# Will this change to a Trainium2 kernel pass its check?

The kernel runs 3 model parts in a row (persimmon, moonl, qwen317) on the 8 cores of one Trainium2 chip. It is written with Tile and Bass and kept as a source tree under src/, which a build step joins into one file. The check builds it, runs it in the instruction-level simulator with the race detector on, and compares the outputs with a reference. The source before the change passes.

## The change

~~~diff
--- a/src/common/consts.py
+++ b/src/common/consts.py
@@ -3,7 +3,7 @@
 from src.common.types import ALU, BF, CORES, F32, MASKED, OWN, P
 ROWS = [("persimmon_g_a", 16), ("persimmon_b_a", 16)]
 LATER = [("moonl_g_a", 12)]
-BLOCKS = [("persimmon_g_m", 16), ("persimmon_b_m", 16), ("persimmon_b_up", 8), ("moonl_g_c", 3), ("moonl_g_m", 12), ("qwen317_g_a", 16)]
+BLOCKS = [("persimmon_g_m", 16), ("persimmon_b_m", 16), ("moonl_g_c", 3), ("moonl_g_m", 12), ("qwen317_g_a", 16)]
 DOWN = ("persimmon_b_down", 16)
 COLS = sum(n for _, n in ROWS + LATER + BLOCKS)
 class Consts:
@@ -12,6 +12,7 @@
         self.mask = ctx.tile("mask", [P, P], BF)
         self.ones = ctx.tile("ones", [P, P], BF)
         self.pick = ctx.tile("pick", [P, OWN], BF)
+        self.kind = ctx.tile("kind", [P, 32], F32)
         self.pick_i = ctx.tile("pick_i", [P, 6, 6 * OWN], BF)
         self.vec, self.at, n = ctx.tile("vec", [P, COLS], F32), {}, 0
         for name, count in ROWS + LATER + BLOCKS:
@@ -34,6 +35,9 @@
         g = ctx.nc.gpsimd
         g.memset(self.mask[:], 0.0)
         g.affine_select(self.mask[:], self.mask[:], pattern=[[-1, P]], compare_op=ALU.is_ge, fill=MASKED, base=0, channel_multiplier=1)
+        g.memset(self.kind[:], 0.0)
+        for n in range(4):
+            g.affine_select(self.kind[:], self.kind[:], pattern=[[-1, 32]], compare_op=ALU.not_equal, fill=1.0, base=-32 * n, channel_multiplier=1)
     def picks(self, ctx, behind):
         g = ctx.nc.gpsimd
         ops = [g.memset(self.pick[:], 0.0)]
@@ -54,7 +58,7 @@
     def later(self, ctx):
         nc, count = ctx.nc, sum(n for _, n in BLOCKS)
         nc.vector.tensor_copy(self.cols(*LATER[0]), self.raw[:])
-        turned = ctx.mem.bank("vecT", [P, count + DOWN[1]], BF, 7)
+        turned = ctx.mem.bank("vecT", [P, count + DOWN[1]], BF, 5)
         nc.tensor.transpose(turned[:], self.rows[:], self.ident[: count + DOWN[1], : count + DOWN[1]])
         nc.vector.tensor_copy(self.vec[:, COLS - count :], turned[:, :count])
         nc.vector.tensor_copy(self.b_down[:], turned[:, count:])
--- a/src/common/places.py
+++ b/src/common/places.py
@@ -9,6 +9,8 @@
     "source": _const(9248, 96), "vec_rows": _const(1632, 256), "vec_raw": _const(1888, 32), "vec_down": _const(1920, 64), "pick_i": _const(2848, 1152),
     "stats": (160 / 1024, *((2144 + 160 * i) / 1024 for i in range(4))),
     "rows": _const(4000, 4096),
+    "b_up_row": _const(4000, 2048), "gb": _const(6048, 1024), "products": (0.5, 7072 / 1024, 7584 / 1024), "kind": _const(1984, 128), "rank": _const(2112, 32),
+    "b_up_kinds": _const(16800, 64), "root_kinds": _const(16864, 32),
     "x_own": _const(8096, 4096),
     "q_raw": _const(8096, 1024), "q_raw_row": _const(9472, 1024), "own_row": _const(9120, 64), "head": _const(9184, 32), "head_block": _const(9216, 32),
     "table": _const(12192, 3072), "swing": _const(15264, 1536),
@@ -28,7 +30,8 @@
     "cs": (0.375, A + 46), "gain_swap": (0.125, A + 46.375), "gains": (0.25, A + 46.5), "gain_row": (0.25, A + 46.75),
     "shift": (1 / 32, A + 56.5 - 1 / 32), "minus_mean": (1 / 32, A + 46.75), "unit": (0.1875, A + 46.5), "shift_row": (0.75, W + 126.5),
     "sq2": (3, A + 51), "x1_hi": (3, A + 56.5), "x1_lo": (3, A + 32), "mean2": (0.375, A + 45), "root2": (0.375, A + 45.375),
-    "x1": (8, A + 24), "h2": (3, A + 36), "h2_all": (9, A, A + 3, A + 9, A + 15),
+    "rank_values": (0.375, A + 45.75), "rank_rounded": (0.1875, A + 46.125), "rank_all": (1.5, A + 36), "root_col": (1 / 32, A + 55.75, A + 55.75 + 1 / 32),
+    "x1": (8, A + 24), "h2": (3.1875, A + 24), "h2_all": (6, A, A + 6, A + 12, A + 18),
     "hid": (12, A + 39), "relu": (1.5, A + 51, A + 52.5, A + 54), "y0": (4, A + 51),
     "part": (6, A + 56, A + 32), "arrived": (6, *(A + 6 * a for a in range(4))),
 }
--- a/src/persimmon/attention.py
+++ b/src/persimmon/attention.py
@@ -3,7 +3,7 @@
 from src.common.arena import Banks
 from src.common.types import BF, CORES, ENGINES, F32, P
 from src.persimmon import config as c
-from src.persimmon import heads, ln1, oproj, qkv, start
+from src.persimmon import heads, ln1, ln2, oproj, qkv, start
 BEHIND, AHEAD = 2, 2
 def scores(ctx, plan, i, h, ring):
     nc, n = ctx.nc, 128 * (i + 1)
@@ -23,7 +23,7 @@
         for h, pT in heads:
             lo = 64 * (h % 2)
             ctx.nc.tensor.matmul(out[lo : lo + 64, :], plan.v[:, k, 64 * h : 64 * h + 64], pT[:, k, :], start=k == 0, stop=k == i)
-def run(ctx, plan, begin_next):
+def run(ctx, plan, late, begin_next):
     nc = ctx.nc
     plan.qT, plan.kT = ctx.tile("qT", [P, c.MY_HEADS, c.TOKENS], BF), ctx.tile("kT", [P, c.PAIRS, c.TOKENS], BF)
     nc.vector.memset(plan.qT[:], 0.0)
@@ -70,6 +70,9 @@
                     turns.dve_norm()
                 elif i == c.TILES - 3 and h == 0:
                     minus = oproj.shift(ctx, plan)
+                    late()
+                elif i == c.TILES - 3 and h == 1:
+                    ln2.kinds(ctx, plan)
                 softmax.exp(ctx, p[:, :n], s[:, :n], one)
                 if project:
                     if h == 2:
@@ -98,7 +101,7 @@
         for on in ("act", "dve"):
             turn_next(ps_t2, on)
             mix_next("dve")
-        for begin in begin_next:
+        for begin in [*begin_next, *ln2.products(ctx, plan, 7)]:
             begin()
         warm.pe(ctx, 2, plan.w_o[0][:, 0, :])
 
--- a/src/persimmon/down.py
+++ b/src/persimmon/down.py
@@ -24,7 +24,7 @@
     nc, n, cols = ctx.nc, c.MY_TOKENS, slice(512 * a, 512 * a + 512)
     y = ring.next([n, 512], F32)
     sums.groups(ctx, y, lambda i: plan.arrived[a][:, i, :], range(c.TILES), False)
-    nc.vector.tensor_tensor(plan.y[:, cols], y[:], plan.x1[:, cols], ALU.add)
+    nc.vector.scalar_tensor_tensor(plan.y[:, cols], y[:], plan.scale[:], plan.x1[:, cols], ALU.mult, ALU.add)
 def run(ctx, plan, done, after):
     plan.sent, plan.arrived = [], [ctx.tile("arrived", [P, c.TILES, 512], BF) for _ in range(CHUNKS)]
     plan.y = ctx.tile("y0", [c.MY_TOKENS, c.WIDTH], BF)
--- a/src/persimmon/ln2.py
+++ b/src/persimmon/ln2.py
@@ -1,19 +1,50 @@
-from src.common import evac, norms, warm
+from src.common import evac
 from src.common.arena import Banks
-from src.common.exchange import gather_chunks
-from src.common.types import ACT, ALU, BF, ENGINES, F32, P
+from src.common.exchange import Exchange
+from src.common.types import ACT, ALU, AX, BF, CORES, ENGINES, F32, P
 from src.persimmon import config as c
 from src.persimmon import oproj
 from src.persimmon.oproj import PARTS
-CHUNKS = (2, 4, 4, 6)
+CHUNK = 4
+RANK = 32
+FOURTH = c.MY_HIDDEN // 4
+def kinds(ctx, plan):
+    nc, kind = ctx.nc, ctx.const.kind
+    plan.rank = ctx.tile("rank", [P, 4], F32)
+    for n, (of, negate) in enumerate(((slice(0, 3), False), (slice(3, 6), True), (slice(1, 6, 3), True), (slice(2, 6, 3), True))):
+        nc.vector.tensor_reduce(plan.rank[:, n : n + 1], kind[:, of], axis=AX.X, op=ALU.add, negate=negate)
+    plan.gb = ctx.tile("gb", [P, c.KT, RANK], BF)
+    nc.vector.memset(plan.gb[:], 0.0)
+    for n, name in enumerate(("persimmon_b_m", "persimmon_g_m")):
+        nc.vector.tensor_copy(plan.gb[:, :, 3 * n : 3 * n + 3], ctx.const.cols(name, c.KT).unsqueeze(2).broadcast_to([P, c.KT, 3]))
+    plan.b_up_kinds, plan.root_kinds = ctx.tile("b_up_kinds", [1, RANK], BF), ctx.tile("root_kinds", [P, 1], BF)
+    nc.vector.memset(plan.b_up_kinds[:], 0.0)
+    nc.vector.memset(plan.b_up_kinds[:, 0:3], 1.0)
+    nc.vector.tensor_tensor(plan.root_kinds[:], kind[:, 0:1], kind[:, 1:2], ALU.add)
+def products(ctx, plan, bank):
+    nc, ps = ctx.nc, ctx.mem.bank("products", [P, FOURTH], F32, bank)
+    rows = lambda a: slice(RANK * a, RANK * a + RANK)
+    def blocks(lo, hi):
+        for k in range(lo, hi):
+            for a in range(4):
+                cols = slice(FOURTH * (a % 2), FOURTH * (a % 2) + FOURTH)
+                nc.tensor.matmul(ps[rows(a), :], plan.gb[:, k, :], plan.w_up[a // 2][:, k, cols], start=k == 0, stop=False)
+    def finish():
+        for a in range(4):
+            nc.tensor.matmul(ps[rows(a), :], plan.b_up_kinds[:], plan.b_up[:, FOURTH * a : FOURTH * a + FOURTH], start=False, stop=True)
+        rounded, plan.products = (ctx.tile("products", [P, FOURTH], BF) for _ in range(2))
+        nc.vector.tensor_copy(rounded[:], ps[:])
+        nc.vector.scalar_tensor_tensor(plan.products[:], rounded[:], plan.rank[:, 3:4], ps[:], ALU.mult, ALU.add)
+    return [lambda: blocks(0, c.KT), finish]
 def run(ctx, plan):
     nc, n, ps, last = ctx.nc, c.MY_TOKENS, plan.x1_ps, len(PARTS) - 1
-    own, sq, hi, lo = (ctx.tile(name, [P, c.KT, n], BF) for name in ("h2", "sq2", "x1_hi", "x1_lo"))
-    plan.x1_halves = hi, lo
+    own, sq, hi, lo = (ctx.tile(name, [P, count, n], BF) for name, count in (("h2", c.KT + 1), ("sq2", c.KT), ("x1_hi", c.KT), ("x1_lo", c.KT)))
+    plan.x1_halves, plan.ranks = (hi, lo), own[:, c.KT, :]
     mean, root = ctx.tile("mean2", [P, n], F32), ctx.tile("root2", [P, n], F32)
     sums = [ctx.mem.bank("sum2", [P, n], F32, bank) for bank in (4, 5)]
     part = lambda tile, b: tile[:, slice(*PARTS[b]), :]
-    wide = lambda row, count: row[:].unsqueeze(1).broadcast_to([P, count, n])
+    chunks = [(lo, lo + CHUNK, ctx.tile("h2_all", [P, CORES, CHUNK * n], BF)) for lo in range(0, c.KT, CHUNK)]
+    plan.ranks_all = ctx.tile("rank_all", [P, CORES, n], BF)
     def add_up(b):
         for total, values in zip(sums, (hi, sq)):
             for m in range(*PARTS[b]):
@@ -22,37 +53,43 @@
         for m in range(*PARTS[b]):
             nc.vector.scalar_tensor_tensor(lo[:, m, :], ps[b][:, m - PARTS[b][0], :], ctx.const.b_down[:, m : m + 1], hi[:, m, :],
                                            ALU.add, ALU.subtract)
-    def scale(first, last):
-        nc.vector.tensor_tensor(own[:, first:last, :], own[:, first:last, :], wide(root, last - first), ALU.mult)
-        for m in range(first, last):
-            evac.affine(ctx, own[:, m, :], own[:, m, :], ctx.const.col("persimmon_g_m", m), ctx.const.col("persimmon_b_m", m))
-    with ctx.tc.manual_schedule(engines=ENGINES):
+    with Exchange(ctx, [tile[:] for _, _, tile in chunks] + [plan.ranks_all[:]], "ln2") as ex, ctx.tc.manual_schedule(engines=ENGINES):
+        waiting = list(chunks)
         for b in range(len(PARTS)):
             oproj.bank(ctx, plan, b)
             nc.vector.tensor_copy(part(hi, b), ps[b][:])
+            for m in range(*PARTS[b]):
+                evac.copy(ctx, own[:, m, :], hi[:, m, :], ctx.const.col("persimmon_g_m", m), on="act" if m % 2 else "dve")
             nc.scalar.activation(part(sq, b), part(hi, b), ACT.Square)
             if b:
                 add_up(b - 1)
-            if b < last - 1:
+            if waiting[0][1] == PARTS[b][1]:
+                first, behind, tile = waiting.pop(0)
+                ex.gather(tile[:], own[:, first:behind, :].rearrange("p k t -> p (k t)"))
+            if b < last:
                 rest(b)
         add_up(last)
-        warm.pe(ctx, 18, plan.w_up[0][:, 0, :])
         nc.scalar.mul(mean[:], sums[0][:], 1.0 / c.WIDTH)
         nc.vector.tensor_tensor(root[:], mean[:], mean[:], ALU.mult)
         nc.vector.scalar_tensor_tensor(root[:], sums[1][:], 1.0 / c.WIDTH, root[:], ALU.mult, ALU.subtract)
-        norms.inverse_root(ctx, root[:], root[:], c.EPS)
-        done = 0
-        for b, (first, behind) in enumerate(PARTS):
-            nc.vector.tensor_tensor(part(own, b), ps[b][:], wide(mean, behind - first), ALU.subtract)
-            for end in (2, 6, 10, c.KT):
-                if done < end <= behind:
-                    scale(done, end)
-                    done = end
-        rest(last - 1)
+        nc.scalar.activation(root[:], root[:], ACT.Ln, bias=ctx.const.eps[c.EPS][:])
+        nc.scalar.activation(root[:], root[:], ACT.Exp, scale=0.5)
+        values, rounded = ctx.tile("rank_values", [P, n], F32), ctx.tile("rank_rounded", [P, n], BF)
+        nc.vector.tensor_scalar_mul(values[:], mean[:], plan.rank[:, 1:2])
+        nc.vector.scalar_tensor_tensor(values[:], root[:], plan.rank[:, 0:1], values[:], ALU.mult, ALU.add)
+        nc.vector.tensor_copy(rounded[:], values[:])
+        nc.vector.scalar_tensor_tensor(plan.ranks, rounded[:], plan.rank[:, 2:3], values[:], ALU.mult, ALU.add)
         rest(last)
-        plan.hg, plan.hg_arrived = gather_chunks(ctx, "ln2", "h2_all", own[:].rearrange("p k t -> p (k t)"), n, CHUNKS)
+        plan.hg_arrived = ex.gather(plan.ranks_all[:], plan.ranks)
+        plan.hg = chunks
 def residual(ctx, plan):
-    nc, n, ring = ctx.nc, c.MY_TOKENS, Banks(ctx, "x1", [6, 7, 4, 5])
+    nc, n, ring = ctx.nc, c.MY_TOKENS, Banks(ctx, "x1", [6, 4, 5, 7])
+    roots, plan.scale = ctx.mem.bank("root", [n, 1], F32, 7), ctx.tile("root_col", [n, 1], F32)
+    nc.tensor.matmul(roots[:], plan.ranks[0:RANK, :], plan.root_kinds[0:RANK, :], start=True, stop=True)
+    square = ctx.tile("root_col", [n, 1], F32)
+    nc.vector.tensor_copy(plan.scale[:], roots[:])
+    nc.vector.tensor_tensor(square[:], plan.scale[:], plan.scale[:], ALU.mult)
+    nc.vector.reciprocal(plan.scale[:], square[:])
     plan.x1 = ctx.tile("x1", [n, c.WIDTH], F32)
     for a in range(c.WIDTH // 512):
         rows = ring.next([n, 512], F32)
--- a/src/persimmon/loads.py
+++ b/src/persimmon/loads.py
@@ -32,6 +32,9 @@
     plan.b_qkv = ctx.tile("b_qkv", [1, 3, c.MY_COLS], BF)
     for n, name in enumerate("qkv"):
         small(ctx, plan.b_qkv[:, n, :], ctx.ins[f"persimmon_b_{name}"].unsqueeze(0), "gpsimd")
+def bias_up(ctx, plan):
+    plan.b_up = ctx.tile("b_up_row", [1, c.MY_HIDDEN], BF)
+    small(ctx, plan.b_up[:], ctx.ins["persimmon_b_up"].unsqueeze(0), "gpsimd")
 def columns(ctx, weight, name, shape, count, order):
     tiles = []
     for a in range(count):
--- a/src/persimmon/up.py
+++ b/src/persimmon/up.py
@@ -2,6 +2,7 @@
 from src.common.pipeline import Pipeline
 from src.common.types import ACT, ALU, BF, CORES, F32, OWN, P
 from src.persimmon import config as c
+from src.persimmon import ln2
 GROUPS = ((0, 1, 2), (3,), (4,), (5,), (6,), (7,))
 RING, RELUS = 6, 3
 def run(ctx, plan):
@@ -24,18 +25,20 @@
                 for m, half, y in ys:
                     for k in range(lo, hi):
                         w = plan.w_up[m // 4][:, k, 128 * (m % 4) : 128 * (m % 4) + 128]
-                        last = nc.tensor.matmul(y[:], w, h4[:, 4 * half : 4 * half + 4, k - lo, :], start=k == 0, stop=k == c.KT - 1)
-                    if hi == c.KT:
-                        _square(ctx, plan, s, m, half, y, s.add("full", last), relus)
-        s.finish([*plan.w_up, *(h for _, _, h in plan.hg)], "full")
-        s.finish([ctx.const.vec, *banks], "act")
+                        nc.tensor.matmul(y[:], w, h4[:, 4 * half : 4 * half + 4, k - lo, :], start=k == 0, stop=False)
+            for m, half, y in ys:
+                rows, cols = slice(ln2.RANK * (m // 2), ln2.RANK * (m // 2) + ln2.RANK), slice(128 * (m % 2), 128 * (m % 2) + 128)
+                last = nc.tensor.matmul(y[:], plan.products[rows, cols], plan.ranks_all[rows, 4 * half : 4 * half + 4, :], start=False, stop=True)
+                _square(ctx, plan, s, m, half, y, s.add("full", last), relus)
+        s.finish([*plan.w_up, plan.products, plan.ranks_all, *(h for _, _, h in plan.hg)], "full")
+        s.finish(banks, "act")
         s.finish([plan.hid, *relus], "dve")
 def _square(ctx, plan, s, m, half, y, full, relus):
     nc, done = ctx.nc, s.count["act"]
     r = relus[done % RELUS]
     s.wait("act", "full", full)
     s.wait("act", "dve", done - RELUS + 1)
-    ready = s.add("act", nc.scalar.activation(r[:], y[:], ACT.Relu, bias=ctx.const.col("persimmon_b_up", m), scale=1.0))
+    ready = s.add("act", nc.scalar.activation(r[:], y[:], ACT.Relu))
     out = plan.hid[:, m, :, 4 * half : 4 * half + 4, :].rearrange("p i r j -> p r i j")
     r4 = r[:].rearrange("p r (i j) -> p r i j", j=OWN)
     s.wait("dve", "act", ready)
--- a/src/schedule.py
+++ b/src/schedule.py
@@ -29,12 +29,14 @@
     loads.biases(ctx, plan)
     loads.own_rows(ctx, plan)
     ctx.const.load_later(ctx)
+    loads.bias_up(ctx, plan)
     loads.o(ctx, plan)
-    attention.run(ctx, plan, oproj.begin(ctx, plan))
-    loads.up(ctx, plan)
+    def late():
+        loads.up(ctx, plan)
+        ctx.const.later(ctx)
+    attention.run(ctx, plan, late, oproj.begin(ctx, plan))
     loads.down(ctx, plan)
     ctx.stage()
-    ctx.const.later(ctx)
     oproj.receive(ctx, plan)
     ln2.run(ctx, plan)
     ctx.stream.hold(plan.hg_arrived)
~~~

## Review

The change moves LayerNorm 2 scaling behind the up projection and adds new tiles in places.py. Which offsets do the new tiles of the change share with tiles already placed in src/common/places.py?

~~~text
$ cat -n src/common/places.py | sed -n '1,57p'
1	SBUF_KB = 207.5
2	W, A = 16.5, 145.0
3	def _const(byte, size):
4	    return (size / 1024, byte / 1024)
5	CONST = {
6	    "ident": _const(0, 256), "mask": _const(256, 256), "ones": _const(512, 256), "pick": _const(768, 32),
7	    "first_rows": _const(8096, 4096),
8	    "vec": _const(800, 480), "eps": (32 / 1024, 1280 / 1024, 1312 / 1024), "own16": _const(1344, 32), "own": _const(1376, 192),
9	    "source": _const(9248, 96), "vec_rows": _const(1632, 256), "vec_raw": _const(1888, 32), "vec_down": _const(1920, 64), "pick_i": _const(2848, 1152),
10	    "stats": (160 / 1024, *((2144 + 160 * i) / 1024 for i in range(4))),
11	    "rows": _const(4000, 4096),
12	    "x_own": _const(8096, 4096),
13	    "q_raw": _const(8096, 1024), "q_raw_row": _const(9472, 1024), "own_row": _const(9120, 64), "head": _const(9184, 32), "head_block": _const(9216, 32),
14	    "table": _const(12192, 3072), "swing": _const(15264, 1536),
15	    "m_turn_k": _const(12192, 512), "m_turn_q": _const(12704, 512), "m_cs": _const(13216, 256),
16	    "spread": _const(7840, 256), "q_table": _const(13472, 2048), "of_batch": _const(15520, 1024),
17	}
18	PERSIMMON = {
19	    "w_qk_in": (4, *(W + 24 + 4 * n for n in range(4))), "w_v_in": (4, W + 40, W + 44), "w_qkv": (24, W),
20	    "w_o": (16, *(W + 24 + 16 * a for a in range(4))),
21	    "w_up": (16, *(W + 88.5 + 16 * m for m in range(2))),
22	    "w_down": (8, W, W + 8, W + 16, W + 120.5),
23	    "h": (24, A), "b_qkv": (1.5, A + 59.5), "bias": (1.5, W + 124.5), "moments": (1 / 32, 1568 / 1024, 1600 / 1024, 2784 / 1024, 2816 / 1024), "b_col": (1, A + 57),
24	    "x_half": (2, W + 88.5, W + 90.5), "x": (4, *(W + 92.5 + 4 * i for i in range(5))), "n1": (4, *(W + 112.5 + 4 * i for i in range(3))),
25	    "qT": (6, A + 24), "kT": (3, A + 30), "v": (3, A + 33), "sq": (2, A + 36), "qn": (2, A + 38, A + 40), "turned": (1, A + 42, A + 43),
26	    "tmp": (2, A + 44), "p": (1.5, A + 47, A + 48.5, A + 50), "pT": (1.5, A + 51.5, A + 53, A + 54.5),
27	    "one": (1 / 32, *(A + 56 + i / 32 for i in range(15))), "mix_out": (3, A + 56.5), "mix_in": (3, A + 59.5),
28	    "cs": (0.375, A + 46), "gain_swap": (0.125, A + 46.375), "gains": (0.25, A + 46.5), "gain_row": (0.25, A + 46.75),
29	    "shift": (1 / 32, A + 56.5 - 1 / 32), "minus_mean": (1 / 32, A + 46.75), "unit": (0.1875, A + 46.5), "shift_row": (0.75, W + 126.5),
30	    "sq2": (3, A + 51), "x1_hi": (3, A + 56.5), "x1_lo": (3, A + 32), "mean2": (0.375, A + 45), "root2": (0.375, A + 45.375),
31	    "x1": (8, A + 24), "h2": (3, A + 36), "h2_all": (9, A, A + 3, A + 9, A + 15),
32	    "hid": (12, A + 39), "relu": (1.5, A + 51, A + 52.5, A + 54), "y0": (4, A + 51),
33	    "part": (6, A + 56, A + 32), "arrived": (6, *(A + 6 * a for a in range(4))),
34	}
35	MOONL = {
36	    "m_w_q": (54, W + 24), "m_w_kv": (10.5, W + 78),
37	    "m_w_lift": (18, W + 88.5), "m_w_kT": (9, W + 106.5),
38	    "m_w_o": (12, W, W + 12, A + 39),
39	    "m_w_gu": (24, W + 24), "m_w_down": (12, W + 48),
40	    "m_n1": (3, W + 115.5), "m_h": (2, W + 118.5), "m_lat_own": (1, W + 120.5), "m_lat": (5, A), "m_latT": (5, A + 5),
41	    "m_qT": (2, A + 10), "m_rot": (1.5, A + 12), "m_t1": (3, A + 13.5), "m_t2": (3, W + 121.5), "m_rotT": (1, W + 124.5),
42	    "m_qL": (5.75, A + 32), "m_p": (1.25, A + 56, A + 57.25, A + 58.5), "m_pT": (2, A + 18, A + 20), "m_mixL": (5.75, A + 24),
43	    "m_mixT": (2, A + 30), "m_one": (1 / 32, *(A + 55 + i / 32 for i in range(16))), "m_sq": (1, A + 38),
44	    "m_x3": (6, A + 32), "m_h3": (2, A), "m_sqT": (2, A + 2), "m_x3_hi": (2, A + 4), "m_x3_lo": (2, A + 6), "m_root": (0.5, A + 8), "m_h3_all": (7.5, W + 88.5, W + 91, W + 96),
45	    "m_hid": (5, A + 44), "m_hid_last": (0.125, A + 15), "m_th": (1.25, A + 10, A + 11.25), "m_gate": (1.25, A + 12.5, A + 13.75),
46	    "m_part": (3, W + 103.5, W + 88.5, A + 55, A + 58, W + 91.5), "m_arrived": (3, A, A + 3, A + 6, A + 16, A + 19), "m_y1": (3, W + 116),
47	}
48	QWEN = {
49	    "k_past": (4, A + 10, W + 106.5, W + 84, W + 110.5), "v_past": (16, W),
50	    "q_kT": (8, W + 16, A + 24), "q_w_qkv": (16, W + 60), "q_w_o": (8, W + 76),
51	    "q_x_own": (0.75, A + 9.25), "q_mine": (1 / 32, A + 9), "q_xT_own": (0.375, W + 119), "q_xT": _const(4000, 3072), "q_yT": (0.375, W + 119.5),
52	    "q_sqT": (3, W + 121), "q_h": (1, W + 31), "q_halves": (1, W + 32), "q_part": (1, W + 35), "q_arrived": (4, A + 39), "q_y2": (1, W + 44), "q_one": (0.125, W + 45),
53	    "q_qk": (1, W + 45.125), "q_u": (1, W + 46.125), "q_t": (1, W + 28), "q_sq2": (1, W + 29), "q_qkv": (0.75, W + 30),
54	    "q_qm": (1, A + 10), "q_p": (1, A + 11), "q_pT": (1, A + 12), "q_dot": (0.5, A + 13), "q_fresh": (0.0625, A + 13.5),
55	    "q_mix": (0.1875, A + 13.625),
56	}
57	PLACES = CONST | PERSIMMON | MOONL | QWEN
~~~

The change inserts late, ln2.kinds and ln2.products into src/persimmon/attention.py. Which PSUM banks and tiles are live at those points?

~~~text
$ cat -n src/persimmon/attention.py | sed -n '1,80p'
1	from concourse import mybir
2	from src.common import evac, softmax, turn, warm
3	from src.common.arena import Banks
4	from src.common.types import BF, CORES, ENGINES, F32, P
5	from src.persimmon import config as c
6	from src.persimmon import heads, ln1, oproj, qkv, start
7	BEHIND, AHEAD = 2, 2
8	def scores(ctx, plan, i, h, ring):
9	    nc, n = ctx.nc, 128 * (i + 1)
10	    s = ring.next([P, max(n, 512)], F32)
11	    for a in range(0, n, 512):
12	        b = min(a + 512, n)
13	        nc.tensor.matmul(s[:, a:b], plan.qT[:, h, 128 * i : 128 * i + 128], plan.kT[:, h // 2, a:b], start=True, stop=b < n)
14	    nc.tensor.matmul(s[:, n - 128 : n], ctx.const.ident[:], ctx.const.mask[:], start=False, stop=True)
15	    return s
16	def turn_p(ctx, i, p, ps_t, on="act"):
17	    ps, pT = ps_t.next([P, c.TILES, P], BF), ctx.tile("pT", [P, c.TILES, P], BF)
18	    turn.blocks(ctx, ps, p, 0, i + 1)
19	    evac.copy(ctx, pT[:, : i + 1, :], ps[:, : i + 1, :], on=on)
20	    return pT
21	def mix(ctx, plan, i, heads, out):
22	    for k in range(i + 1):
23	        for h, pT in heads:
24	            lo = 64 * (h % 2)
25	            ctx.nc.tensor.matmul(out[lo : lo + 64, :], plan.v[:, k, 64 * h : 64 * h + 64], pT[:, k, :], start=k == 0, stop=k == i)
26	def run(ctx, plan, begin_next):
27	    nc = ctx.nc
28	    plan.qT, plan.kT = ctx.tile("qT", [P, c.MY_HEADS, c.TOKENS], BF), ctx.tile("kT", [P, c.PAIRS, c.TOKENS], BF)
29	    nc.vector.memset(plan.qT[:], 0.0)
30	    plan.v = ctx.tile("v", [P, c.TILES, c.MY_COLS], BF)
31	    plan.send = ctx.tile("mix_out", [P, CORES, c.PAIRS, c.TILES, 16], BF)
32	    plan.h = ctx.tile("h", [P, c.KT, c.TOKENS], BF)
33	    ps_qk, ps_v, ps_t, ps_m = (Banks(ctx, name, [bank]) for name, bank in (("qk", 0), ("v", 1), ("turn", 6), ("mix", 7)))
34	    ps_t2 = Banks(ctx, "turn", [0, 6])
35	    one_bank, two_banks, ps_ln = Banks(ctx, "s", [2, 3, 4]), Banks(ctx, "s2", [2, 4]), Banks(ctx, "ln1", [5])
36	    waiting, turned_p, pending = [], [], []
37	    def scale_next():
38	        if pending:
39	            softmax.scale(ctx, *pending.pop())
40	    def turn_next(ring, on="act"):
41	        i, h, p = waiting.pop(0)
42	        turned_p.append((i, h, turn_p(ctx, i, p, ring, on)))
43	    def mix_next(on):
44	        (i, h, first), (_, _, second) = turned_p.pop(0), turned_p.pop(0)
45	        out = ps_m.next([P, P], F32)
46	        mix(ctx, plan, i, ((h, first), (h + 1, second)), out)
47	        evac.copy(ctx, plan.send[:, :, h // 2, i, :], out[:].rearrange("p (s j) -> p s j", j=16), on=on)
48	    with ctx.tc.manual_schedule(engines=ENGINES | {mybir.EngineType.Pool}):
49	        turned = start.run(ctx, plan)
50	        for i in range(c.TILES):
51	            project = qkv.Project(ctx, plan, i + AHEAD, ps_qk, ps_v) if i + AHEAD < c.TILES else None
52	            stats = ln1.Moments(ctx, plan, i + AHEAD + 1) if i + AHEAD + 1 < c.TILES else None
53	            turns = heads.Turn(ctx, plan, project) if project else None
54	            for h in range(c.MY_HEADS):
55	                n, p, one = 128 * (i + 1), ctx.tile("p", [P, c.TOKENS], BF), ctx.tile("one", [P, 4], F32)
56	                s = scores(ctx, plan, i, h, one_bank if n <= 512 else two_banks)
57	                if not project and len(turned_p) > 1:
58	                    mix_next("dve")
59	                if len(waiting) >= BEHIND:
60	                    turn_next(ps_t if project else ps_t2)
61	                waiting.append((i, h, p))
62	                softmax.top(ctx, s[:, :n], one)
63	                scale_next()
64	                pending.append((p[:, :n], one))
65	                if stats and h < 2:
66	                    stats.take(2 * h, 2 * h + 2)
67	                elif stats and h == 2:
68	                    normed = ln1.rows(ctx, plan, i + AHEAD + 1, moments)
69	                elif project and h == 3:
70	                    turns.dve_norm()
71	                elif i == c.TILES - 3 and h == 0:
72	                    minus = oproj.shift(ctx, plan)
73	                softmax.exp(ctx, p[:, :n], s[:, :n], one)
74	                if project:
75	                    if h == 2:
76	                        turns.act_square()
77	                    project.quarter(h)
78	                if h == 2:
79	                    if project:
80	                        turns.dve_sum()
~~~

The diff changes the LayerNorm 2 file, and PARTS steers its gathers. How does the old src/persimmon/ln2.py order its work, and what does residual use?

~~~text
$ cat -n src/persimmon/ln2.py | sed -n '1,62p'
1	from src.common import evac, norms, warm
2	from src.common.arena import Banks
3	from src.common.exchange import gather_chunks
4	from src.common.types import ACT, ALU, BF, ENGINES, F32, P
5	from src.persimmon import config as c
6	from src.persimmon import oproj
7	from src.persimmon.oproj import PARTS
8	CHUNKS = (2, 4, 4, 6)
9	def run(ctx, plan):
10	    nc, n, ps, last = ctx.nc, c.MY_TOKENS, plan.x1_ps, len(PARTS) - 1
11	    own, sq, hi, lo = (ctx.tile(name, [P, c.KT, n], BF) for name in ("h2", "sq2", "x1_hi", "x1_lo"))
12	    plan.x1_halves = hi, lo
13	    mean, root = ctx.tile("mean2", [P, n], F32), ctx.tile("root2", [P, n], F32)
14	    sums = [ctx.mem.bank("sum2", [P, n], F32, bank) for bank in (4, 5)]
15	    part = lambda tile, b: tile[:, slice(*PARTS[b]), :]
16	    wide = lambda row, count: row[:].unsqueeze(1).broadcast_to([P, count, n])
17	    def add_up(b):
18	        for total, values in zip(sums, (hi, sq)):
19	            for m in range(*PARTS[b]):
20	                nc.tensor.matmul(total[:], ctx.const.ones[:], values[:, m, :], start=m == 0, stop=m == c.KT - 1)
21	    def rest(b):
22	        for m in range(*PARTS[b]):
23	            nc.vector.scalar_tensor_tensor(lo[:, m, :], ps[b][:, m - PARTS[b][0], :], ctx.const.b_down[:, m : m + 1], hi[:, m, :],
24	                                           ALU.add, ALU.subtract)
25	    def scale(first, last):
26	        nc.vector.tensor_tensor(own[:, first:last, :], own[:, first:last, :], wide(root, last - first), ALU.mult)
27	        for m in range(first, last):
28	            evac.affine(ctx, own[:, m, :], own[:, m, :], ctx.const.col("persimmon_g_m", m), ctx.const.col("persimmon_b_m", m))
29	    with ctx.tc.manual_schedule(engines=ENGINES):
30	        for b in range(len(PARTS)):
31	            oproj.bank(ctx, plan, b)
32	            nc.vector.tensor_copy(part(hi, b), ps[b][:])
33	            nc.scalar.activation(part(sq, b), part(hi, b), ACT.Square)
34	            if b:
35	                add_up(b - 1)
36	            if b < last - 1:
37	                rest(b)
38	        add_up(last)
39	        warm.pe(ctx, 18, plan.w_up[0][:, 0, :])
40	        nc.scalar.mul(mean[:], sums[0][:], 1.0 / c.WIDTH)
41	        nc.vector.tensor_tensor(root[:], mean[:], mean[:], ALU.mult)
42	        nc.vector.scalar_tensor_tensor(root[:], sums[1][:], 1.0 / c.WIDTH, root[:], ALU.mult, ALU.subtract)
43	        norms.inverse_root(ctx, root[:], root[:], c.EPS)
44	        done = 0
45	        for b, (first, behind) in enumerate(PARTS):
46	            nc.vector.tensor_tensor(part(own, b), ps[b][:], wide(mean, behind - first), ALU.subtract)
47	            for end in (2, 6, 10, c.KT):
48	                if done < end <= behind:
49	                    scale(done, end)
50	                    done = end
51	        rest(last - 1)
52	        rest(last)
53	        plan.hg, plan.hg_arrived = gather_chunks(ctx, "ln2", "h2_all", own[:].rearrange("p k t -> p (k t)"), n, CHUNKS)
54	def residual(ctx, plan):
55	    nc, n, ring = ctx.nc, c.MY_TOKENS, Banks(ctx, "x1", [6, 7, 4, 5])
56	    plan.x1 = ctx.tile("x1", [n, c.WIDTH], F32)
57	    for a in range(c.WIDTH // 512):
58	        rows = ring.next([n, 512], F32)
59	        for m in range(4):
60	            for k, half in enumerate(plan.x1_halves):
61	                nc.tensor.matmul(rows[:, 128 * m : 128 * m + 128], half[:, 4 * a + m, :], ctx.const.ident[:], start=k == 0, stop=k == 1)
62	        nc.scalar.activation(plan.x1[:, 512 * a : 512 * a + 512], rows[:], ACT.Identity, bias=plan.shift[:, 1:2])
~~~

The diff replaces gather_chunks by the class Exchange from src/common/exchange.py. How does Exchange count arrivals, which semaphores does it use, and what does gather return?

~~~text
$ cat -n src/common/exchange.py | sed -n '1,80p'
1	from concourse import mybir
2	from concourse.replica_groups import get_cc_xor_peer_info
3	from src.common import order
4	from src.common.types import BF, CORES, GROUP, OWN, P
5	class Exchange:
6	    def __init__(self, ctx, outs, stream):
7	        self.ctx = ctx
8	        self.block = ctx.tc.collective(replica_groups=GROUP, shared_outs=outs, sems=len(outs), stream=stream)
9	    def __enter__(self):
10	        self.handle, self.sent = self.block.__enter__(), 0
11	        return self
12	    def __exit__(self, *error):
13	        return self.block.__exit__(*error)
14	    def _send(self, out, in_, **pattern):
15	        cc, sem = self.handle, self.handle.sems[self.sent]
16	        self.sent += 1
17	        inc = cc.remote_dma_broadcast_einops(out, in_, remote_sem=sem, **pattern)
18	        self.trigger = cc.last_trigger
19	        return cc.wait_inc(sem, inc, acquire=[out])
20	    def gather(self, out, in_, pattern="R p f -> S p R f", **sizes):
21	        return self._send(out, in_, repeat=pattern, sizes=sizes or None)
22	    def scatter(self, out, in_, pattern="R p S f -> S p R f", **sizes):
23	        return self._send(out, in_, rearrange=pattern, sizes=sizes or None)
24	def gather(ctx, stream, out, in_, pattern="R p f -> S p R f", **sizes):
25	    with Exchange(ctx, [out], stream) as ex:
26	        wait = ex.gather(out, in_, pattern, **sizes)
27	    ctx.trigger = ex.trigger
28	    return wait
29	def scatter(ctx, stream, out, in_, pattern="R p S f -> S p R f", **sizes):
30	    with Exchange(ctx, [out], stream) as ex:
31	        wait = ex.scatter(out, in_, pattern, **sizes)
32	    ctx.trigger = ex.trigger
33	    return wait
34	def gather_chunks(ctx, stream, place, own, n, counts):
35	    cuts = [sum(counts[:k]) for k in range(len(counts) + 1)]
36	    chunks = [(lo, hi, ctx.tile(place, [P, CORES, (hi - lo) * n], BF)) for lo, hi in zip(cuts, cuts[1:])]
37	    with Exchange(ctx, [tile[:] for _, _, tile in chunks], stream) as ex:
38	        for lo, hi, tile in chunks:
39	            last = ex.gather(tile[:], own[:, lo * n : hi * n])
40	    return chunks, last
41	def to_rank0(ctx, stream, pieces, wholes, own=lambda: None, then=lambda: None, engines=(mybir.EngineType.Pool, mybir.EngineType.SP)):
42	    tc = ctx.tc
43	    with tc.collective(replica_groups=GROUP, shared_outs=wholes, sems=1, stream=stream) as cc:
44	        (got,) = cc.sems
45	        for arm in tc.SwitchCoreId(list(engines), n=128):
46	            rank = arm.logical % CORES
47	            if rank:
48	                peer = get_cc_xor_peer_info(arm.logical, rank)
49	                for slot, mine in pieces:
50	                    cc.remote_dma(slot(rank), mine, remote_sem=got, pid=peer.peer_pid, routing_id=peer.peer_routing_id,
51	                                  dma_engine_mask=peer.peer_dma_mask)
52	            else:
53	                total = sum(bin(get_cc_xor_peer_info(arm.logical + r, r).peer_dma_mask).count("1") for r in range(1, CORES))
54	                cc.wait_entry_barrier(synchronizes=wholes)
55	                own()
56	                cc.wait_inc(got, total * len(pieces), acquire=wholes)
57	                then()
58	class Publish:
59	    def __init__(self, ctx, name, n, y, blocks, direct=False):
60	        self.ctx, self.name, at, half = ctx, name, 0, y.shape[-1] // 2
61	        whole = ctx.nc.dram_tensor(f"whole_{name}", [sum(hi - lo for lo, hi in blocks), CORES, OWN, y.shape[-1]], BF)
62	        self.pieces, self.own, self.stores = [], [], []
63	        for lo, hi in blocks:
64	            part, mine, one = whole[at : at + hi - lo], y[OWN * lo : OWN * hi, :], hi - lo == 1
65	            self.pieces.append((lambda rank, part=part, one=one: part[0, rank] if one else part[:, rank], mine))
66	            if direct:
67	                rows = [(ctx.outs[n][128 * i + OWN : 128 * i + 128, :], part[i - lo, 1:].rearrange("r j f -> (r j) f")) for i in range(lo, hi)]
68	                self.own += [(ctx.outs[n][128 * i : 128 * i + OWN, :], y[OWN * i : OWN * i + OWN, :]) for i in range(lo, hi)]
69	            else:
70	                rows = [(ctx.outs[n][128 * lo : 128 * hi, :], part.rearrange("i r j f -> (i r j) f"))]
71	                self.own.append((self.pieces[-1][0](0), mine))
72	            cuts = [slice(None)] if direct else [slice(0, half), slice(half, None)]
73	            self.stores += [(out[:, a], in_[:, a]) for out, in_ in rows for a in cuts]
74	            at += hi - lo
75	        self.flat = whole[:, :, :, :].rearrange("i r j f -> (i r j) f")
76	    def _copy(self, pairs, queue):
77	        return [queue.dma_start(out=out, in_=in_) for out, in_ in pairs]
78	    def run(self, pieces=(), wholes=()):
79	        sync = self.ctx.nc.sync
80	        to_rank0(self.ctx, f"publish_{self.name}", [*pieces, *self.pieces], [*wholes, self.flat],
~~~

Open hazard: b_up_row, gb and products share bytes 4000 to 8096 with rows. Where are rows and first_rows used?

~~~text
$ grep -rnE '"rows"|"spread"|"first_rows"|"swing"|"q_xT"|causal|const\.first|b_up|"x_own"|"bias"|load_rows|\.residual|"cs"|const\.later' src
src/qwen317/loads.py:36:    plan.spread = ctx.tile("spread", [P, c.ROWS], BF)
src/qwen317/take.py:10:    factor, plan.residual = ctx.tile("q_mine", [P, 1], F32), ctx.tile("q_x_own", [P, BLOCKS, c.BATCH], F32)
src/qwen317/take.py:12:    nc.vector.tensor_tensor(plan.residual[:], hi[:, :, OWN], lo[:, :, OWN], ALU.add)
src/qwen317/take.py:13:    nc.vector.tensor_scalar_mul(plan.residual[:], plan.residual[:], factor[:])
src/qwen317/take.py:21:    own, plan.xT = ctx.tile("q_xT_own", [P, BLOCKS, c.BATCH], BF), ctx.tile("q_xT", [P, CORES, BLOCKS * c.BATCH], BF)
src/qwen317/take.py:22:    nc.vector.scalar_tensor_tensor(own[:], ps[:], 0.5, plan.residual[:], ALU.mult, ALU.add)
src/schedule.py:27:    heads.load_rows(ctx, plan)
src/schedule.py:28:    ctx.const.first(ctx)
src/schedule.py:37:    ctx.const.later(ctx)
src/common/consts.py:6:BLOCKS = [("persimmon_g_m", 16), ("persimmon_b_m", 16), ("persimmon_b_up", 8), ("moonl_g_c", 3), ("moonl_g_m", 12), ("qwen317_g_a", 16)]
src/common/consts.py:33:    def causal(self, ctx):
src/common/places.py:7:    "first_rows": _const(8096, 4096),
src/common/places.py:11:    "rows": _const(4000, 4096),
src/common/places.py:12:    "x_own": _const(8096, 4096),
src/common/places.py:14:    "table": _const(12192, 3072), "swing": _const(15264, 1536),
src/common/places.py:16:    "spread": _const(7840, 256), "q_table": _const(13472, 2048), "of_batch": _const(15520, 1024),
src/common/places.py:23:    "h": (24, A), "b_qkv": (1.5, A + 59.5), "bias": (1.5, W + 124.5), "moments": (1 / 32, 1568 / 1024, 1600 / 1024, 2784 / 1024, 2816 / 1024), "b_col": (1, A + 57),
src/common/places.py:28:    "cs": (0.375, A + 46), "gain_swap": (0.125, A + 46.375), "gains": (0.25, A + 46.5), "gain_row": (0.25, A + 46.75),
src/common/places.py:51:    "q_x_own": (0.75, A + 9.25), "q_mine": (1 / 32, A + 9), "q_xT_own": (0.375, W + 119), "q_xT": _const(4000, 3072), "q_yT": (0.375, W + 119.5),
src/persimmon/down.py:37:        ln2.residual(ctx, plan)
src/persimmon/config.py:18:    "persimmon_w_up": (None, EIGHT), "persimmon_b_up": (EIGHT,), "persimmon_w_down": (EIGHT, None),
src/persimmon/start.py:10:    plan.w_qkv, plan.bias = ctx.tile("w_qkv", [P, 3, c.KT, c.MY_COLS], BF), ctx.tile("bias", [P, 3, c.MY_COLS], BF)
src/persimmon/start.py:44:            ctx.const.causal(ctx)
src/persimmon/up.py:38:    ready = s.add("act", nc.scalar.activation(r[:], y[:], ACT.Relu, bias=ctx.const.col("persimmon_b_up", m), scale=1.0))
src/persimmon/loads.py:12:    plan.rows = ctx.tile("rows", [2, c.WIDTH], BF)
src/persimmon/loads.py:17:    plan.x = ctx.tile("x_own", [c.MY_TOKENS + 1, c.WIDTH], BF)
src/persimmon/qkv.py:15:        self.ps = ctx.mem.bank("bias", [P, self.hi - self.lo, c.MY_COLS], F32, bank)
src/persimmon/heads.py:7:def load_rows(ctx, plan):
src/persimmon/heads.py:8:    plan.raw_rows = ctx.tile("first_rows", [SIDE, c.WIDTH], BF)
src/persimmon/heads.py:16:    turned, by_column = ctx.mem.bank("rows", [P, 16, count], BF, bank), rows.rearrange("r (p k) -> r k p", k=16)
src/persimmon/heads.py:29:    plan.cs = ctx.tile("cs", [P, 2, c.TILES, c.ROT], BF)
src/persimmon/heads.py:34:    plan.swing = ctx.tile("swing", [P, c.TILES, 2, 2 * c.ROT], F32)
~~~

The attention run starts with start.run, which likely uses the rows and the mask. What does src/persimmon/start.py do on Pool and which tiles does it read?

~~~text
$ cat -n src/persimmon/start.py | sed -n '1,78p'
1	from src.common import warm
2	from src.common.arena import Banks
3	from src.common.types import BF, P
4	from src.persimmon import config as c
5	from src.persimmon import heads, ln1, qkv
6	QK, V = 0, 1
7	def run(ctx, plan):
8	    nc, ring = ctx.nc, Banks(ctx, "ln1", [4, 5])
9	    ps_qk, ps_v = Banks(ctx, "qk", [0, 2]), Banks(ctx, "v", [1, 3])
10	    plan.w_qkv, plan.bias = ctx.tile("w_qkv", [P, 3, c.KT, c.MY_COLS], BF), ctx.tile("bias", [P, 3, c.MY_COLS], BF)
11	    plan.b_col = ctx.tile("b_col", [P, c.KT, 32], BF)
12	    nc.vector.memset(plan.b_col[:], 0.0)
13	    scale = lambda part, lo, hi, on: qkv.scale(ctx, plan, part, range(lo, hi), on)
14	    transpose = lambda i, half, on: ln1.transpose(ctx, plan, i, normed[i], half, ring, on)
15	    stats, normed, turned = [ln1.Moments(ctx, plan, i) for i in range(3)], {}, {}
16	    vectors = heads.turn_rows(ctx, plan.rows[:], 7)
17	    warm.pe(ctx, 2, plan.xs[0][0][:, :512], 3)
18	    stats[0].take(0, 4)
19	    moments = stats[0].root()
20	    heads.take_vectors(ctx, vectors)
21	    nc.scalar.copy(plan.b_col[:, :, 0:1], vectors[:, :, 1:2])
22	    stats[1].take(0, 1)
23	    normed[0] = ln1.rows(ctx, plan, 0, moments)
24	    stats[1].take(1, 4)
25	    transpose(0, 0, "act")
26	    transpose(0, 1, "dve")
27	    rows = heads.turn_rows(ctx, plan.raw_rows[:], 7)
28	    warm.pe(ctx, 2, plan.xs[0][0][:, :512], 3)
29	    normed[1] = ln1.rows(ctx, plan, 1, stats[1].root())
30	    scale(QK, 0, 4, "dve")
31	    transpose(1, 0, "act")
32	    transpose(1, 1, "dve")
33	    first, bias = qkv.Project(ctx, plan, 0, ps_qk, ps_v), qkv.Bias(ctx, plan, QK, 6)
34	    bias.blocks(range(4))
35	    first.blocks(QK, range(4))
36	    heads.spread_gains(ctx, plan, 3)
37	    for lo in (4, 8, 12):
38	        scale(QK, lo, lo + 4, "dve")
39	        bias.blocks(range(lo, lo + 4))
40	        first.blocks(QK, range(lo, lo + 4))
41	        if lo == 4:
42	            heads.take_angles(ctx, plan, rows)
43	            heads.tables(ctx, plan)
44	            ctx.const.causal(ctx)
45	    bias.finish("act")
46	    scale(V, 6, 16, "dve")
47	    second = qkv.Project(ctx, plan, 1, ps_qk, ps_v)
48	    second.blocks(QK, range(4))
49	    first.bias(QK)
50	    turns = [heads.Turn(ctx, plan, project) for project in (first, second)]
51	    turns[0].act_square()
52	    turns[0].dve_sum()
53	    turns[0].act_root()
54	    scale(V, 0, 6, "act")
55	    turns[0].dve_norm()
56	    turned[0] = turns[0].pool_turn(nc.gpsimd)
57	    second.blocks(QK, range(4, 16))
58	    second.bias(QK)
59	    bias = qkv.Bias(ctx, plan, V, 6)
60	    bias.blocks(range(16))
61	    bias.finish("act")
62	    stats[2].take(0, 4)
63	    normed[2] = ln1.rows(ctx, plan, 2, stats[2].root())
64	    first.blocks(V, range(16))
65	    turns[1].act_square()
66	    turns[1].dve_sum()
67	    turns[1].act_root()
68	    turns[1].dve_norm()
69	    first.bias(V)
70	    first.keep_v()
71	    transpose(2, 0, "act")
72	    transpose(2, 1, "dve")
73	    qkv.transpose(ctx, plan, 0, turned[0], Banks(ctx, "turn", [7]))
74	    turned[1] = turns[1].pool_turn(nc.gpsimd)
75	    second.blocks(V, range(16))
76	    second.bias(V)
77	    second.keep_v()
78	    return turned
~~~

The Exchange class opens tc.collective with one semaphore for each output, and wait_inc acquires the output. Where in lib is the collective defined, with its entry barrier and its source release?

~~~text
$ grep -rnE 'def (collective|wait_inc|wait_entry_barrier|remote_dma_broadcast_einops|manual_schedule|tile_critical|last_trigger)|shared_outs' lib/concourse
(library or docs, not printed)
~~~

In the changed kernel the tile rows is created in loads.py line 12 and read in start.py line 16, after bias_up; in src/ x_own over first_rows has that order too. The lib grep pointed to tile.py line 692 on. How do its waits and source release work?

~~~text
$ cat -n lib/concourse/tile.py | sed -n '684,763p'
(library or docs, not printed)
~~~

tile.py lines 710 to 711 deal with the triggers that broadcast and transfer-table verbs issue: a wait on such a trigger shows that the source has been read by the send of this core, not that data has arrived anywhere. Open hazard: products and ranks_all are matmul operands of 32 partitions at bases 0, 32, 64 and 96, and the matmuls behind products write PSUM at those bases. Which docs lines restrict a matmul at partition 96, or state what start clears in PSUM?

~~~text
$ grep -rnE '(base|start(ing)?).{0,14}partition.{0,60}(96|64)|0, ?32, ?64(, ?96)?|tile_position|start=True.{0,80}(clear|overwrit|zero|bank)|zero region' docs
(library or docs, not printed)
~~~

Docs 01-tensor-engine line 431 names the start partitions 0, 32, 64 and 96 for the derived tile position, and by 02-psum line 14 a start=True matmul clears its bank only in the quadrants that it writes, so the groups of products on bank 7 stay apart. Which docs lines cover manual_schedule, or the release of a slot?

~~~text
$ grep -rnE 'manual_schedule|(slot|tile|overlap).{0,80}(releas|lifetime|last (read|use|access))' docs
(library or docs, not printed)
~~~

The docs grep pointed to 02-tile.md line 184 on manual_schedule. Does a Pool DMA ahead of the region hold the region back?

~~~text
$ cat -n docs/trainium-docs/programming-models/02-tile.md | sed -n '180,192p'
(library or docs, not printed)
~~~

The docs grep also pointed to 02-tile.md line 48 on tiles placed by hand. Whose waits does a first write on overlapping bytes get: those of earlier written tiles, or of all readers including later ones?

~~~text
$ cat -n docs/trainium-docs/programming-models/02-tile.md | sed -n '44,68p'
(library or docs, not printed)
~~~

02-tile.md line 48 says, for tiles placed with offset=, that a first write waits for the last use of tiles written earlier on the same bytes, which orders b_up_row behind rows and x1 behind h2.

## Verdict

1. The change sends hi times g unnormalised. Matmuls on 32-row blocks add minus mean times G plus deviation times B; down.py divides by the squared deviation. High and low parts restore precision, and the algebra agrees.
2. b_up_row (byte 4000) lies on rows, which start.py line 16 reads after bias_up. 02-tile.md line 48 makes the first write wait for the last use; x_own over first_rows already stands in that order. Line 184 adds no region barrier.
3. x1 (A+24 to A+32) now covers h2 (A+24 to A+27.1875). The root matmul precedes the x1 writes, and tile.py lines 710 to 711 tie a wait on the trigger of a broadcast send to this core's read of its source.
4. w_up covers the x slots and the first two n1 slots; the attention lines gate the Moments and ln1 calls by i + 3 < TILES, so they precede late.
5. products on bank 7 follows the mixes. The four products groups occupy separate quadrants, which 02-psum.md line 14 clears separately. The bases 0, 32, 64 and 96 are those that 01-tensor-engine.md line 431 names.
6. In the up section, dropping vec fits, since Relu no longer reads it; products and ranks_all are listed.
7. Open: the readers of rows inside heads.py, and rounding against the tolerance. The weightiest, item 2, likely resolves as a wait. The kernel likely passes.

Forecast: passes.

## The check

~~~text
tile_stack_persimmon_moonl_qwen317.py: 46 modules, 1920 lines
Relative error of output 0 in the simulator: 3.818e-03
Relative error of output 1 in the simulator: 5.253e-03
Relative error of output 2 in the simulator: 5.517e-03
1 passed
~~~

## What the pass rests on

The check printed 1 passed, with relative errors of 3.818e-03, 5.253e-03 and 5.517e-03. In the changed src/persimmon/ln2.py, in which order do the root matmul that reads plan.ranks and the first write of x1 stand?

~~~text
$ cat -n src/persimmon/ln2.py | sed -n '48,100p'
48	    def add_up(b):
49	        for total, values in zip(sums, (hi, sq)):
50	            for m in range(*PARTS[b]):
51	                nc.tensor.matmul(total[:], ctx.const.ones[:], values[:, m, :], start=m == 0, stop=m == c.KT - 1)
52	    def rest(b):
53	        for m in range(*PARTS[b]):
54	            nc.vector.scalar_tensor_tensor(lo[:, m, :], ps[b][:, m - PARTS[b][0], :], ctx.const.b_down[:, m : m + 1], hi[:, m, :],
55	                                           ALU.add, ALU.subtract)
56	    with Exchange(ctx, [tile[:] for _, _, tile in chunks] + [plan.ranks_all[:]], "ln2") as ex, ctx.tc.manual_schedule(engines=ENGINES):
57	        waiting = list(chunks)
58	        for b in range(len(PARTS)):
59	            oproj.bank(ctx, plan, b)
60	            nc.vector.tensor_copy(part(hi, b), ps[b][:])
61	            for m in range(*PARTS[b]):
62	                evac.copy(ctx, own[:, m, :], hi[:, m, :], ctx.const.col("persimmon_g_m", m), on="act" if m % 2 else "dve")
63	            nc.scalar.activation(part(sq, b), part(hi, b), ACT.Square)
64	            if b:
65	                add_up(b - 1)
66	            if waiting[0][1] == PARTS[b][1]:
67	                first, behind, tile = waiting.pop(0)
68	                ex.gather(tile[:], own[:, first:behind, :].rearrange("p k t -> p (k t)"))
69	            if b < last:
70	                rest(b)
71	        add_up(last)
72	        nc.scalar.mul(mean[:], sums[0][:], 1.0 / c.WIDTH)
73	        nc.vector.tensor_tensor(root[:], mean[:], mean[:], ALU.mult)
74	        nc.vector.scalar_tensor_tensor(root[:], sums[1][:], 1.0 / c.WIDTH, root[:], ALU.mult, ALU.subtract)
75	        nc.scalar.activation(root[:], root[:], ACT.Ln, bias=ctx.const.eps[c.EPS][:])
76	        nc.scalar.activation(root[:], root[:], ACT.Exp, scale=0.5)
77	        values, rounded = ctx.tile("rank_values", [P, n], F32), ctx.tile("rank_rounded", [P, n], BF)
78	        nc.vector.tensor_scalar_mul(values[:], mean[:], plan.rank[:, 1:2])
79	        nc.vector.scalar_tensor_tensor(values[:], root[:], plan.rank[:, 0:1], values[:], ALU.mult, ALU.add)
80	        nc.vector.tensor_copy(rounded[:], values[:])
81	        nc.vector.scalar_tensor_tensor(plan.ranks, rounded[:], plan.rank[:, 2:3], values[:], ALU.mult, ALU.add)
82	        rest(last)
83	        plan.hg_arrived = ex.gather(plan.ranks_all[:], plan.ranks)
84	        plan.hg = chunks
85	def residual(ctx, plan):
86	    nc, n, ring = ctx.nc, c.MY_TOKENS, Banks(ctx, "x1", [6, 4, 5, 7])
87	    roots, plan.scale = ctx.mem.bank("root", [n, 1], F32, 7), ctx.tile("root_col", [n, 1], F32)
88	    nc.tensor.matmul(roots[:], plan.ranks[0:RANK, :], plan.root_kinds[0:RANK, :], start=True, stop=True)
89	    square = ctx.tile("root_col", [n, 1], F32)
90	    nc.vector.tensor_copy(plan.scale[:], roots[:])
91	    nc.vector.tensor_tensor(square[:], plan.scale[:], plan.scale[:], ALU.mult)
92	    nc.vector.reciprocal(plan.scale[:], square[:])
93	    plan.x1 = ctx.tile("x1", [n, c.WIDTH], F32)
94	    for a in range(c.WIDTH // 512):
95	        rows = ring.next([n, 512], F32)
96	        for m in range(4):
97	            for k, half in enumerate(plan.x1_halves):
98	                nc.tensor.matmul(rows[:, 128 * m : 128 * m + 128], half[:, 4 * a + m, :], ctx.const.ident[:], start=k == 0, stop=k == 1)
99	        nc.scalar.activation(plan.x1[:, 512 * a : 512 * a + 512], rows[:], ACT.Identity, bias=plan.shift[:, 1:2])
~~~

Lines 85 to 99 show that the root matmul on line 88 reads plan.ranks, part of h2, before line 99 first writes x1 over those bytes. Does the check still pass when the matmul and its three vector instructions stand behind the loop?

The order in residual lets h2 at A+24 end before x1 is written at A+24. With the root matmul behind the loop, the first ACT write of x1 waits for that matmul, the last use of h2. The matmul writes bank 7, where the rows of a = 3 lie until ACT has copied them, and manual order keeps that copy behind the first ACT write. Each waits on the other, so Tile's scheduler should report a deadlock at the build.

~~~diff
--- a/src/persimmon/ln2.py
+++ b/src/persimmon/ln2.py
@@ -85,11 +85,7 @@
 def residual(ctx, plan):
     nc, n, ring = ctx.nc, c.MY_TOKENS, Banks(ctx, "x1", [6, 4, 5, 7])
     roots, plan.scale = ctx.mem.bank("root", [n, 1], F32, 7), ctx.tile("root_col", [n, 1], F32)
-    nc.tensor.matmul(roots[:], plan.ranks[0:RANK, :], plan.root_kinds[0:RANK, :], start=True, stop=True)
     square = ctx.tile("root_col", [n, 1], F32)
-    nc.vector.tensor_copy(plan.scale[:], roots[:])
-    nc.vector.tensor_tensor(square[:], plan.scale[:], plan.scale[:], ALU.mult)
-    nc.vector.reciprocal(plan.scale[:], square[:])
     plan.x1 = ctx.tile("x1", [n, c.WIDTH], F32)
     for a in range(c.WIDTH // 512):
         rows = ring.next([n, 512], F32)
@@ -97,4 +93,8 @@
             for k, half in enumerate(plan.x1_halves):
                 nc.tensor.matmul(rows[:, 128 * m : 128 * m + 128], half[:, 4 * a + m, :], ctx.const.ident[:], start=k == 0, stop=k == 1)
         nc.scalar.activation(plan.x1[:, 512 * a : 512 * a + 512], rows[:], ACT.Identity, bias=plan.shift[:, 1:2])
+    nc.tensor.matmul(roots[:], plan.ranks[0:RANK, :], plan.root_kinds[0:RANK, :], start=True, stop=True)
+    nc.vector.tensor_copy(plan.scale[:], roots[:])
+    nc.vector.tensor_tensor(square[:], plan.scale[:], plan.scale[:], ALU.mult)
+    nc.vector.reciprocal(plan.scale[:], square[:])
 
~~~

The build should stop with a deadlock from Tile's scheduler: the first x1 write likely waits for the root matmul, and the root matmul for bank 7 behind the ACT copy of a = 3.

~~~text
tile_stack_persimmon_moonl_qwen317.py: 46 modules, 1920 lines
E   concourse.bass_interp.DeadlockException: Deadlock detected!
E   Tile x1_2571 (needed by I-2581, InstActivation from src/persimmon/ln2.py:95) is waiting for a slot of tag 'x1_353' of pool 'arena' (bufs=1); live tiles on the bytes of that tag's free slots: h2_1647.
E   Tile root_2568 (needed by I-2612, InstMatmult from src/persimmon/ln2.py:96) is waiting for a slot of tag 'root_350' of pool 'banks' (bufs=1); live tiles on the bytes of that tag's free slots: x1_2602.
E   Tile m_w_o_2789 (needed by I-6027, InstRemoteWaitInc from src/common/stream.py:14) is waiting for a slot of tag 'm_w_o_375' of pool 'arena' (bufs=1); live tiles on the bytes of that tag's free slots: w_down_1588, w_down_1593.
E   Tile m_w_o_2945 (needed by I-6060, InstRemoteWaitInc from src/common/stream.py:14) is waiting for a slot of tag 'm_w_o_395' of pool 'arena' (bufs=1); live tiles on the bytes of that tag's free slots: w_down_1593, w_down_1598.
E   If tiles on the same bytes must be live at the same time, give one of them other bytes, for example with offset= or a larger ring window.
Core 0 deadlocked waiting for tile slot x1_2571 (space=SB, bytes=1048576, tag=Some("x1_353_arena_95")) in I-2581
Core 0 deadlocked waiting for tile slot root_2568 (space=PSUM, bytes=262144, tag=Some("root_350_banks_98")) in I-2612
Core 0 deadlocked waiting for tile slot m_w_o_2789 (space=SB, bytes=1572864, tag=Some("m_w_o_375_arena_95")) in I-6027
Core 0 deadlocked waiting for tile slot m_w_o_2945 (space=SB, bytes=1572864, tag=Some("m_w_o_395_arena_95")) in I-6060
(cores stuck: [0]; every core's waits and its program are in check.log)
1 failed
~~~

## Why

The change puts h2 at A+24 in src/common/places.py, where x1 also starts. In residual of src/persimmon/ln2.py the root matmul reads h2 through plan.ranks ahead of the x1 writes and takes bank 7 before the rows of a = 3. The second run bears this out: with that matmul and its three vector instructions behind the loop, Tile's scheduler stopped the build with a deadlock, x1 waiting for the bytes of h2 and root for the bank of the last x1 rows. The runs do not separate the shared bytes from the shared bank, nor isolate b_up_row over rows. In these runs the build held where no read of h2 stood behind an x1 write on its bytes, and failed where one did and its output needed a bank still held by x1 rows.

Read before the verdict: src/common/places.py:1-57, src/persimmon/attention.py:1-80, src/persimmon/ln2.py:1-62, src/common/exchange.py:1-80, src/persimmon/start.py:1-78, lib/concourse/tile.py:684-763, docs/trainium-docs/programming-models/02-tile.md:180-192, docs/trainium-docs/programming-models/02-tile.md:44-68.
